# Will this change to a Trainium2 kernel pass its check?

The kernel runs 4 model parts in a row (moonenc, mixerb, ret350, qwenmoe) on the 8 cores of one Trainium2 chip. It is written with Tile and Bass and kept as a source tree under src/, which a build step joins into one file. The check builds it, runs it in the instruction-level simulator with the race detector on, and compares the outputs with a reference. The source before the change passes.

## The change

~~~diff
--- a/src/common/order.py
+++ b/src/common/order.py
@@ -1,9 +1,7 @@
 from concourse import mybir
 from src.common.types import ACT, BF16, F32
 WARM_COLUMNS, WARM_US = 512, 0.216
-def after(ctx, later, earlier, reason):
-    info = mybir.DependencyInfo(mybir.DependencyClass.Sync, mybir.DependencyReason.DATA)
-    ctx.tc.add_manual_dep(later.ins, earlier.ins.name, info, reason=reason)
+SYNC = mybir.DependencyInfo(mybir.DependencyClass.Sync, mybir.DependencyReason.DATA)
 def warm(ctx, bank, us):
     zero = ctx.held("zero")
     ps = ctx.mem.bank("warm", bank, [128, WARM_COLUMNS], F32)
--- a/src/common/stream.py
+++ b/src/common/stream.py
@@ -1,14 +1,18 @@
 from src.common.arena import bytes_of, round_up
-from src.common.order import after
+from src.common.order import SYNC
 PIECE = 512 * 1024
-RATE = 0.33e6
-FLIGHT = 3
-class Small:
-    def __init__(self, issue):
-        self.issue, self.last = issue, None
+RATE = 0.31e6
+FLIGHT = 4
+SEMAPHORES = 16
+STEP = 16
 class Load:
     def __init__(self, name, shape, dtype, last, parts):
         self.name, self.shape, self.dtype, self.last, self.parts = name, shape, dtype, last, parts
+        self.size = round_up(bytes_of(shape, dtype))
+class Small:
+    size = 0
+    def __init__(self, parts):
+        self.parts = parts
 def rows(name, key, kp, kt, cols, last, dtype, pick=lambda ap: ap, extra=None, order="(k p) n -> p k n"):
     step = max(1, PIECE // (kp * cols * 2))
     def parts(t, ins):
@@ -19,57 +23,57 @@
     return Load(name, [kp + 1 if extra else kp, kt, cols], dtype, last, parts)
 class Stream:
     def __init__(self, ctx, loads):
-        self.ctx, self.loads, self.tiles = ctx, loads, {}
-        self.pieces, self.next, self.issued = [], 0, []
-        self._place()
-    def _place(self):
-        at, self.at, self.before = 0, [], []
-        ring = self.ctx.mem.ring_bytes
-        spans = []
-        for load in self.loads:
-            if isinstance(load, Small):
-                self.at.append(0)
-                self.before.append([])
-                spans.append((0, 0))
-                continue
-            size = round_up(bytes_of(load.shape, load.dtype))
-            assert size <= ring, load.name
-            at = 0 if at + size > ring else at
+        self.ctx, self.loads, self.tiles, self.queue, self.next = ctx, loads, {}, [], 0
+        self.sems = [ctx.tc.alloc_semaphore(f"stream{k}") for k in range(SEMAPHORES)]
+        at, spans, self.at, self.before = 0, [], [], []
+        for load in loads:
+            assert load.size <= ctx.mem.ring_bytes
+            at = 0 if at + load.size > ctx.mem.ring_bytes else at
             self.at.append(at)
-            self.before.append([j for j, (a, b) in enumerate(spans) if a < at + size and at < b])
-            spans.append((at, at + size))
-            at += size
+            self.before.append([j for j, (a, b) in enumerate(spans) if a < at + load.size and at < b])
+            spans.append((at, at + load.size))
+            at += load.size
     def _refill(self, now):
-        k = self.next
-        if k == len(self.loads) or any(self.ctx.mem.place[self.loads[j].last] >= now for j in self.before[k]):
+        k, ctx = self.next, self.ctx
+        if k == len(self.loads) or any(ctx.mem.place[self.loads[j].last] >= now for j in self.before[k] if self.loads[j].size):
             return False
-        load = self.loads[k]
+        load, sem = self.loads[k], self.sems[k % SEMAPHORES]
+        if isinstance(load, Small):
+            pieces = load.parts(ctx)
+        else:
+            tile = self.tiles[load.name] = ctx.mem.ring_tile(load.name, load.shape, load.dtype, self.at[k])
+            pieces = [(tile, out, src) for out, src in load.parts(tile, ctx.ins)]
+        self.queue += [(sem, *piece) for piece in pieces]
         self.next += 1
-        if isinstance(load, Small):
-            self.pieces.append(load)
-            return True
-        tile = self.tiles[load.name] = self.ctx.mem.ring_tile(load.name, load.shape, load.dtype, self.at[k])
-        self.pieces += load.parts(tile, self.ctx.ins)
         return True
     def window(self, stage, us, gate=None):
-        left, now = us * RATE, self.ctx.mem.place[stage]
-        while left > 0 and (self.pieces or self._refill(now)):
-            piece = self.pieces.pop(0)
-            if isinstance(piece, Small):
-                piece.issue(self.ctx, self.ctx.nc.sync)
-                continue
-            out, src = piece
-            dma = self.ctx.nc.sync.dma_start(out=out, in_=src)
-            if gate is not None:
-                after(self.ctx, dma, gate, "weights stay behind the exchange")
-                gate = None
-            if len(self.issued) >= FLIGHT:
-                after(self.ctx, dma, self.issued[-FLIGHT], "few pieces in flight")
-            self.issued.append(dma)
-            size = 2 * out.shape[0]
-            for s in out.shape[1:]:
-                size *= s
-            left -= size
+        left, now, chosen = us * RATE, self.ctx.mem.place[stage], []
+        while left > 0 and (self.queue or self._refill(now)):
+            chosen.append(self.queue.pop(0))
+            left -= transfer(chosen[-1][2])
+        if not chosen:
+            return
+        tc, sp, done, count, issued = self.ctx.tc, self.ctx.nc.sync, {}, {}, []
+        with tc.tile_critical(name="stream", done=done) as section:
+            for sem, tile, out, src in chosen:
+                big = transfer(out) > PIECE // 8
+                if big and len(issued) >= FLIGHT:
+                    sp.wait_ge(*issued[-FLIGHT])
+                sp.dma_start(out=out, in_=src).then_inc(sem, STEP)
+                count.setdefault(sem.num, [sem, 0, {}])
+                count[sem.num][1] += STEP
+                count[sem.num][2][tile.name] = tile
+                if big:
+                    issued.append((sem, count[sem.num][1]))
+            for sem, total, tiles in count.values():
+                done[(sem, total)] = [t[:] for t in tiles.values()]
+        if gate is not None:
+            tc.add_manual_dep(section, gate.ins.name, SYNC, reason="weights stay behind the exchange")
     def __getitem__(self, name):
         return self.tiles[name]
+def transfer(ap):
+    size = 2 * ap.shape[0]
+    for s in ap.shape[1:]:
+        size *= s
+    return size
 
--- a/src/common/vectors.py
+++ b/src/common/vectors.py
@@ -4,14 +4,14 @@
 BANK = 6
 def buffers(first, last):
     return {"vectors.rows": (256, first, first), "vectors": (COUNT * 4, first, last)}
-def load(ctx, engine):
-    rows, at = ctx.tile("vectors.rows", [COUNT, 128], BF16), 0
-    ctx.kept["vectors.rows"] = rows
+def load(ctx):
+    rows, at, out = ctx.keep("vectors.rows", [COUNT, 128], BF16), 0, []
     for key, n in ROWS.items():
         src = ctx.ins[key].rearrange("(a z n) -> z a n", a=2, z=2) if n == 2 else ctx.ins[key].rearrange("(k p) -> k p", p=128)
         dst = rows[at : at + n].rearrange("z (a n) -> z a n", a=2) if n == 2 else rows[at : at + n]
-        engine.dma_start(out=dst, in_=src)
+        out.append((rows, dst, src))
         at += n
+    return out
 def turn(ctx):
     ps = ctx.mem.bank("vectors", BANK, [128, COUNT], BF16)
     ctx.nc.tensor.transpose(ps[:], ctx.held("vectors.rows")[:], ctx.held("ident")[:COUNT, :COUNT])
--- a/src/mixerb/prepare.py
+++ b/src/mixerb/prepare.py
@@ -4,18 +4,18 @@
 from src.mixerb.plan import LINES
 GAIN_T, BIAS_T, GAIN_C = range(3)
 BANK = 6
-def load(ctx, sp):
-    ins = ctx.ins
+def load(ctx):
+    ins, out = ctx.ins, []
     spread = ctx.keep("x.gain", [OWN, 3, WIDTH], BF16)
     for j, key in enumerate(("mixerb_g_t0", "mixerb_b_t0", "mixerb_g_c0")):
-        sp.dma_start(out=spread[:, j, :], in_=ins[key][:].partition_broadcast(OWN))
+        out.append((spread, spread[:, j, :], ins[key][:].partition_broadcast(OWN)))
     lines, at = ctx.tile("x.lines", [1, sum(n for _, _, n in LINES)], BF16), 0
     for name, key, n in LINES:
-        sp.dma_start(out=lines[:, at : at + n], in_=ins[key][None, :])
+        out.append((lines, lines[:, at : at + n], ins[key][None, :]))
         ctx.kept[f"x.{name}"] = lines[:, at : at + n]
         at += n
     btd = ctx.keep("x.btd", [1, OWN], BF16)
-    sp.dma_start(out=btd[:], in_=own_line(ins["mixerb_b_td0"], ctx.core(sp)))
+    return out + [(btd, btd[:], own_line(ins["mixerb_b_td0"], ctx.core(ctx.nc.sync)))]
 def turn(ctx):
     nc = ctx.nc
     ps = ctx.mem.bank("x.btd", BANK, [OWN, 1], F32)
--- a/src/moonenc/start.py
+++ b/src/moonenc/start.py
@@ -12,14 +12,14 @@
     raw = ctx.keep("m.turn.raw", [OWN, 2, TURNED // 2], BF16)
     for j, key in enumerate(("moonenc_cos", "moonenc_sin")):
         act.dma_start(out=raw[:, j, :], in_=own(ins[key], ctx.core(act)))
-def load_later(ctx, engine):
-    ins, gain = ctx.ins, ctx.held("m.gain")
+def load_later(ctx):
+    ins, gain, out = ctx.ins, ctx.held("m.gain"), []
     for j, (i, key) in enumerate(((0, "moonenc_g_m"), (1, "moonenc_g_a"), (1, "moonenc_g_m"))):
-        engine.dma_start(out=gain[:, j + 1, :], in_=ins[key][i : i + 1, :].partition_broadcast(OWN)[:, 0, :])
+        out.append((gain, gain[:, j + 1, :], ins[key][i : i + 1, :].partition_broadcast(OWN)[:, 0, :]))
     line = ctx.keep("m.line", [1, LAYERS, WIDTH], BF16)
-    engine.dma_start(out=line[:], in_=ins["moonenc_b_down"][None])
+    out.append((line, line[:], ins["moonenc_b_down"][None]))
     ctx.kept["m.hT.up"] = hT = ctx.tile("m.hT.up", [KP + 1, KT, OWN], BF16)
-    engine.dma_start(out=hT[KP : KP + 1, 0, :], in_=ctx.held("ones")[:1, :OWN])
+    return out + [(hT, hT[KP : KP + 1, 0, :], ctx.held("ones")[:1, :OWN])]
 def run(ctx):
     nc, raw, x = ctx.nc, ctx.held("m.turn.raw"), ctx.held("m.x")
     got = ctx.keep("m.got", [128, TILES, GOT], BF16)
--- a/src/qwenmoe/prepare.py
+++ b/src/qwenmoe/prepare.py
@@ -2,12 +2,14 @@
 from src.common.types import ACT, ALU, BF16
 from src.qwenmoe.config import COLS, FT, HALF, HEADS, MASKED, ROWS, TILES
 BANK = 6
-def load(ctx, engine):
+def load(ctx):
+    out = []
     raw = ctx.keep("q.raw", [128, 2, TILES, HEADS, HALF], BF16)
     for j, key in enumerate(("qwenmoe_cos", "qwenmoe_sin")):
         for a in range(HEADS):
-            engine.dma_start(out=raw[:, j, :, a, :], in_=ctx.ins[key].rearrange("(k p) n -> p k n", p=128))
-    engine.dma_start(out=ctx.keep("q.b_v", [1, COLS], BF16)[:], in_=ctx.ins["qwenmoe_b_v"][None, :])
+            out.append((raw, raw[:, j, :, a, :], ctx.ins[key].rearrange("(k p) n -> p k n", p=128)))
+    b_v = ctx.keep("q.b_v", [1, COLS], BF16)
+    return out + [(b_v, b_v[:], ctx.ins["qwenmoe_b_v"][None, :])]
 def tables(ctx):
     nc, raw = ctx.nc, ctx.held("q.raw")
     table = ctx.keep("q.cs", [128, 2, 8, TILES, 16], BF16)
--- a/src/ret350/tables.py
+++ b/src/ret350/tables.py
@@ -5,17 +5,18 @@
 BANK = 6
 def half(ctx, engine):
     return ctx.core(engine) % 2
-def load(ctx, sp):
-    nc = ctx.nc
+def load(ctx):
+    nc, out = ctx.nc, []
     raw = ctx.keep("r.raw", [128, 2, TILES, PAIRS], BF16)
     for j, key in enumerate(("ret350_cos", "ret350_sin")):
-        sp.dma_start(out=raw[:, j], in_=ctx.ins[key].rearrange("(k p) n -> p k n", p=128))
+        out.append((raw, raw[:, j], ctx.ins[key].rearrange("(k p) n -> p k n", p=128)))
     rate = ctx.keep("r.rate", [128, 1], BF16)
-    sp.dma_start(out=rate[:], in_=ctx.ins["ret350_log_decay"][:].partition_broadcast(128))
+    out.append((rate, rate[:], ctx.ins["ret350_log_decay"][:].partition_broadcast(128)))
     place = np.arange(ROWS).reshape(TILES, 16, 8).transpose(2, 0, 1).reshape(TILES, 128).T
     ahead = nc.inline_tensor(np.ascontiguousarray(np.stack([e * HALF - place for e in range(2)]).astype(np.float32)), name="first_query_minus_key")
     lead = ctx.keep("r.lead", [128, TILES], F32)
-    sp.dma_start(out=lead[:], in_=ahead[bass.ds(half(ctx, sp), 1)].rearrange("a p k -> (a p) k"))
+    out.append((lead, lead[:], ahead[bass.ds(half(ctx, nc.sync), 1)].rearrange("a p k -> (a p) k")))
+    return out
 def run(ctx):
     rotation(ctx)
     decay(ctx)
--- a/src/schedule.py
+++ b/src/schedule.py
@@ -11,6 +11,7 @@
 STAGES = moonenc_plan.STAGES + mixerb_plan.STAGES + ret350_plan.STAGES + qwenmoe_plan.STAGES
 def start(c):
     consts.make(c)
+    c.core(c.nc.sync)
     moonenc_start.load(c)
     c.stream.window("start", 11)
     warm(c, 7, 2.6)
@@ -57,7 +58,7 @@
     retain.send(c)
     tail.residual(c)
     tail.project(c)
-    c.stream.window("ret350.project", 24, c.gate)
+    c.stream.window("ret350.project", 28, c.gate)
     ret350_end.open_next(c)
     tail.up(c)
     qwenmoe_prepare.fold(c, "kq")
~~~

## Review

The change replaces single DMAs tracked by Tile with tile_critical sections on the sync queue using 16 manual semaphores. This asks how program in src/schedule.py is set up.

~~~text
$ cat -n src/schedule.py | sed -n '77,110p'
77	def program(tc, ins, outs):
78	    buffers = consts.buffers(STAGES[0], STAGES[-1]) | vectors.buffers(STAGES[0], STAGES[-1])
79	    buffers |= moonenc_plan.buffers() | mixerb_plan.buffers() | ret350_plan.buffers() | qwenmoe_plan.buffers()
80	    first, second = moonenc_plan.loads(0), moonenc_plan.loads(1)
81	    loads = first[:4] + [Small(moonenc_start.load_later), Small(vectors.load), Small(tables.load)] + first[4:]
82	    loads += [Small(mixerb_prepare.load)] + second + [Small(qwenmoe_prepare.load)]
83	    loads += mixerb_plan.loads() + ret350_plan.loads() + qwenmoe_plan.loads()
84	    ctx = Ctx(tc, ins, outs, STAGES, buffers, loads)
85	    with ctx.stack, tc.manual_schedule():
86	        for part in (start, moonenc, mixerb, ret350, qwenmoe):
87	            part(ctx)
~~~

The change relies on tile_critical with a done map. The documentation may state the contract of a critical section. Which pages mention tile_critical or manual semaphores?

~~~text
$ grep -rnE 'tile_critical|alloc_semaphore|critical' docs
(library or docs, not printed)
~~~

The docs grep pointed to docs/trainium-docs/programming-models/02-tile.md lines 118 to 173 on critical sections. The read asks what a section with done waits for and what its counts mean.

~~~text
$ cat -n docs/trainium-docs/programming-models/02-tile.md | sed -n '112,182p'
(library or docs, not printed)
~~~

The read asks how the moonenc plan lays out its loads, their last stages and the buffers of the small tiles.

~~~text
$ cat -n src/moonenc/plan.py | sed -n '1,70p'
1	from src.common.stream import rows
2	from src.common.types import BF16
3	from src.moonenc.config import GOT, HEADS, HEAD, HIDDEN, HT, KP, KT, LAYERS, OWN, TILES, TURNED, WIDTH
4	STAGES = ["start"] + [f"moonenc.{i}.{s}" for i in range(LAYERS) for s in ("qkv", "attend", "project", "mlp")] + ["moonenc.end"]
5	WIDE = "(p k) n -> p k n"
6	def buffers():
7	    first, last = "start", "moonenc.end"
8	    sizes = {
9	        "m.x": WIDTH * 2,
10	        "m.gain": 2 * LAYERS * WIDTH * 2,
11	        "m.line": LAYERS * WIDTH * 2,
12	        "m.turn": 2 * TURNED * 2,
13	        "m.turn.raw": TURNED * 2,
14	        "m.stats": 64,
15	        "m.diag": 256,
16	        "m.h": WIDTH * 2,
17	        "m.hT": KT * OWN * 2,
18	        "m.hT.up": KT * OWN * 2,
19	        "m.send": HEADS * 3 * HEAD * 2,
20	        "m.got": TILES * GOT * 2,
21	        "m.t1": HEADS * TURNED * 2,
22	        "m.t2": HEADS * TURNED * 2,
23	        "m.qT": TILES * 256,
24	        "m.kT": TILES * 256,
25	        "m.mixN": TILES * HEAD * 2,
26	        "m.mix": WIDTH * 2,
27	        "m.hid": HT * OWN * 2,
28	    }
29	    for k in range(2):
30	        sizes |= {f"m.negmax{k}": 64, f"m.diag{k}": 256, f"m.prob{k}": TILES * 256, f"m.rec{k}": 64}
31	    return {name: (size, first, last) for name, size in sizes.items()}
32	def loads(i):
33	    out, stage = [], f"moonenc.{i}."
34	    def pick(ap):
35	        return ap[i]
36	    for w in ("k", "q", "v"):
37	        out.append(rows(stage + w, f"moonenc_w_{w}", KP, KT, WIDTH, stage + "qkv", BF16, pick, order=WIDE))
38	    out.append(rows(stage + "o", "moonenc_w_o", KP, KT, WIDTH, stage + "project", BF16, pick, order=WIDE))
39	    out.append(rows(stage + "up", "moonenc_w_up", KP, KT, HIDDEN, stage + "mlp", BF16, pick, lambda ins: ins["moonenc_b_up"][i : i + 1, :], WIDE))
40	    out.append(rows(stage + "down", "moonenc_w_down", 128, HT, WIDTH, stage + "mlp", BF16, pick))
41	    return out
~~~

The schedule lists Small loads from moonenc_start. The read asks which tiles start.py writes and reads around load_later, including m.hT.up and ones.

~~~text
$ cat -n src/moonenc/start.py | sed -n '1,60p'
1	from src.common.order import warm
2	from src.common.rows import own
3	from src.common.types import ACT, ALU, BF16, F32
4	from src.moonenc.config import GOT, KP, KT, LAYERS, OWN, TILES, TURNED, WIDTH
5	X_BANK, WARM_BANK = 0, 7
6	def load(ctx):
7	    act, ins = ctx.nc.scalar, ctx.ins
8	    x = ctx.keep("m.x", [OWN, WIDTH], BF16)
9	    act.dma_start(out=x[:], in_=own(ins["moonenc_x"], ctx.core(act)))
10	    gain = ctx.keep("m.gain", [OWN, 2 * LAYERS, WIDTH], BF16)
11	    act.dma_start(out=gain[:, 0, :], in_=ins["moonenc_g_a"][0:1, :].partition_broadcast(OWN)[:, 0, :])
12	    raw = ctx.keep("m.turn.raw", [OWN, 2, TURNED // 2], BF16)
13	    for j, key in enumerate(("moonenc_cos", "moonenc_sin")):
14	        act.dma_start(out=raw[:, j, :], in_=own(ins[key], ctx.core(act)))
15	def load_later(ctx, engine):
16	    ins, gain = ctx.ins, ctx.held("m.gain")
17	    for j, (i, key) in enumerate(((0, "moonenc_g_m"), (1, "moonenc_g_a"), (1, "moonenc_g_m"))):
18	        engine.dma_start(out=gain[:, j + 1, :], in_=ins[key][i : i + 1, :].partition_broadcast(OWN)[:, 0, :])
19	    line = ctx.keep("m.line", [1, LAYERS, WIDTH], BF16)
20	    engine.dma_start(out=line[:], in_=ins["moonenc_b_down"][None])
21	    ctx.kept["m.hT.up"] = hT = ctx.tile("m.hT.up", [KP + 1, KT, OWN], BF16)
22	    engine.dma_start(out=hT[KP : KP + 1, 0, :], in_=ctx.held("ones")[:1, :OWN])
23	def run(ctx):
24	    nc, raw, x = ctx.nc, ctx.held("m.turn.raw"), ctx.held("m.x")
25	    got = ctx.keep("m.got", [128, TILES, GOT], BF16)
26	    nc.vector.memset(got[:, :, GOT - 1 :], 1.0)
27	    ctx.net.open(got[:, :, : GOT - 1])
28	    ident = ctx.held("ident")
29	    res = ctx.kept["m.res"] = ctx.mem.bank("m.res", X_BANK, [OWN, WIDTH], F32)
30	    nc.tensor.matmul(res[:], ident[:OWN, :OWN], x[:], start=True, stop=False, skip_group_check=True)
31	    warm(ctx, WARM_BANK, 1.0)
32	    turn = ctx.keep("m.turn", [OWN, 2, TURNED // 2, 2], BF16)
33	    for k in range(2):
34	        nc.scalar.activation(turn[:, 0, :, k], raw[:, 0, :], ACT.Copy)
35	        nc.scalar.activation(turn[:, 1, :, k], raw[:, 1, :], ACT.Copy, scale=-1.0 if k == 0 else 1.0)
~~~

The earlier lines did not show the piece sizes. The read asks how rows builds its pieces and what the extra argument adds in src/common/stream.py.

~~~text
$ cat -n src/common/stream.py | sed -n '1,76p'
1	from src.common.arena import bytes_of, round_up
2	from src.common.order import after
3	PIECE = 512 * 1024
4	RATE = 0.33e6
5	FLIGHT = 3
6	class Small:
7	    def __init__(self, issue):
8	        self.issue, self.last = issue, None
9	class Load:
10	    def __init__(self, name, shape, dtype, last, parts):
11	        self.name, self.shape, self.dtype, self.last, self.parts = name, shape, dtype, last, parts
12	def rows(name, key, kp, kt, cols, last, dtype, pick=lambda ap: ap, extra=None, order="(k p) n -> p k n"):
13	    step = max(1, PIECE // (kp * cols * 2))
14	    def parts(t, ins):
15	        src = pick(ins[key]).rearrange(order, p=kp)
16	        cuts = [(k, min(k + step, kt)) for k in range(0, kt, step)]
17	        out = [(t[:kp, a:b, :], src[:, a:b, :]) for a, b in cuts]
18	        return out + ([(t[kp : kp + 1, 0, :], extra(ins))] if extra else [])
19	    return Load(name, [kp + 1 if extra else kp, kt, cols], dtype, last, parts)
20	class Stream:
21	    def __init__(self, ctx, loads):
22	        self.ctx, self.loads, self.tiles = ctx, loads, {}
23	        self.pieces, self.next, self.issued = [], 0, []
24	        self._place()
25	    def _place(self):
26	        at, self.at, self.before = 0, [], []
27	        ring = self.ctx.mem.ring_bytes
28	        spans = []
29	        for load in self.loads:
30	            if isinstance(load, Small):
31	                self.at.append(0)
32	                self.before.append([])
33	                spans.append((0, 0))
34	                continue
35	            size = round_up(bytes_of(load.shape, load.dtype))
36	            assert size <= ring, load.name
37	            at = 0 if at + size > ring else at
38	            self.at.append(at)
39	            self.before.append([j for j, (a, b) in enumerate(spans) if a < at + size and at < b])
40	            spans.append((at, at + size))
41	            at += size
42	    def _refill(self, now):
43	        k = self.next
44	        if k == len(self.loads) or any(self.ctx.mem.place[self.loads[j].last] >= now for j in self.before[k]):
45	            return False
46	        load = self.loads[k]
47	        self.next += 1
48	        if isinstance(load, Small):
49	            self.pieces.append(load)
50	            return True
51	        tile = self.tiles[load.name] = self.ctx.mem.ring_tile(load.name, load.shape, load.dtype, self.at[k])
52	        self.pieces += load.parts(tile, self.ctx.ins)
53	        return True
54	    def window(self, stage, us, gate=None):
55	        left, now = us * RATE, self.ctx.mem.place[stage]
56	        while left > 0 and (self.pieces or self._refill(now)):
57	            piece = self.pieces.pop(0)
58	            if isinstance(piece, Small):
59	                piece.issue(self.ctx, self.ctx.nc.sync)
60	                continue
61	            out, src = piece
62	            dma = self.ctx.nc.sync.dma_start(out=out, in_=src)
63	            if gate is not None:
64	                after(self.ctx, dma, gate, "weights stay behind the exchange")
65	                gate = None
66	            if len(self.issued) >= FLIGHT:
67	                after(self.ctx, dma, self.issued[-FLIGHT], "few pieces in flight")
68	            self.issued.append(dma)
69	            size = 2 * out.shape[0]
70	            for s in out.shape[1:]:
71	                size *= s
72	            left -= size
73	    def __getitem__(self, name):
74	        return self.tiles[name]
~~~

The docs showed that done counts from entry, adds the entry count to waits, and keeps the drains when a written tensor is left out; the tile ones is read by load_later and not listed. Hazards named: an intermediate wait inside a window met by later pieces on one semaphore; the unlisted tile ones. The tile ones is the source of one DMA of load_later. Which lines of src create, write and read ones?

~~~text
$ grep -rnE '"ones"|ones =' src
src/qwenmoe/attend.py:30:            accumulate(self.nc, self.st[:, t, :], [(self.ctx.held("ones")[:], self.diag[:])], start=False)
src/qwenmoe/qkv.py:23:        pairs = [(ctx.held("ones")[:1, :], ctx.held("q.b_v")[:])]
src/mixerb/tokens.py:23:    nc, w, got, ones = ctx.nc, ctx.stream, ctx.held("x.got"), ctx.held("ones")
src/mixerb/channels.py:9:    nc, ones, ident, x = ctx.nc, ctx.held("ones"), ctx.held("ident"), ctx.held("x.keep")
src/mixerb/channels.py:19:    nc, ones, x1 = ctx.nc, ctx.held("ones"), ctx.held("x.x1")
src/mixerb/channels.py:33:    nc, ones, res, hid = ctx.nc, ctx.held("ones"), ctx.held("x.res"), ctx.held("x.hid")
src/mixerb/prepare.py:22:    nc.tensor.matmul(ps[:], ctx.held("x.btd")[:], ctx.held("ones")[:1, :1], start=True, stop=True)
src/common/flip.py:11:    rows, ones = x.shape[0], ctx.held("ones")
src/common/consts.py:2:BUFFERS = {"ident": 256, "ones": 256, "ones32": 512, "neg_half": 64, "twos": 64, "zero": 1024, "preload": 64}
src/common/consts.py:9:    ones = ctx.keep("ones", [128, 128], BF16)
src/common/norms.py:28:    ones, twos = ctx.held("ones"), ctx.held("twos")
src/moonenc/tail.py:16:    nc, w, res, ones = ctx.nc, ctx.stream, ctx.held("m.res"), ctx.held("ones")
src/moonenc/start.py:22:    engine.dma_start(out=hT[KP : KP + 1, 0, :], in_=ctx.held("ones")[:1, :OWN])
src/moonenc/attend.py:37:            self.nc.tensor.matmul(self.st[j][:, lo:hi, :], self.ctx.held("ones")[:], wide, start=False, stop=True, skip_group_check=True)
~~~

The grep on ones showed one creation in src/common/consts.py. In stream.py several pieces of one load share a semaphore. Which lines of the docs speak of a wait below the total on a semaphore that several DMAs increment?

~~~text
$ grep -rnE 'DMAs? .*(same|one|share[sd]?|own) semaphore|semaphore.*(in flight|per DMA|each DMA)|race.*semaphore|wait_ge.*DMA' docs/trainium-docs
(library or docs, not printed)
~~~

The sizes fix the piece counts and decide which pieces count as big. What sizes do the loads have in the plans?

~~~text
$ grep -rnE 'rows\(|Load\(|^(ROWS|OWN|TILES|WIDTH|HIDDEN|KP|KT|PAIRS|COLS|HEADS|HALF|COUNT|FT|HT)' src
src/qwenmoe/config.py:1:ROWS, OWN, TILES = 256, 32, 2
src/qwenmoe/config.py:2:WIDTH = 2048
src/qwenmoe/config.py:3:FT = 8
src/qwenmoe/config.py:4:HEADS, HEAD, HALF = 2, 128, 64
src/qwenmoe/config.py:5:COLS = 256
src/qwenmoe/plan.py:33:        return rows("qwenmoe." + name, "qwenmoe_w_" + name, 128, 2 * FT, COLS, last, BF16)
src/qwenmoe/prepare.py:31:                fold_rows(ctx, dst, view(raw[:, k, :]), gain[:, k : k + 1], view(raw[:, FT + k, :]), gain[:, FT + k : FT + k + 1])
src/mixerb/config.py:1:OWN, TILES = 80, 5
src/mixerb/config.py:2:WIDTH, KT = 768, 6
src/mixerb/config.py:6:HIDDEN, HT = 3072, 24
src/mixerb/plan.py:39:        rows("mixerb.tu", "mixerb_w_tu0", 128, TILES, TOKEN_HIDDEN, tokens, BF16),
src/mixerb/plan.py:40:        rows("mixerb.td", "mixerb_w_td0", 128, TT, 640, tokens, BF16),
src/mixerb/plan.py:41:        rows("mixerb.up", "mixerb_w_c0up", 128, KT, HIDDEN, up, BF16),
src/mixerb/plan.py:42:        rows("mixerb.down", "mixerb_w_c0down", 128, HT, WIDTH, down, BF16),
src/ret350/config.py:1:ROWS, OWN, TILES = 512, 64, 4
src/ret350/config.py:2:WIDTH, KT = 1024, 8
src/ret350/config.py:6:PAIRS = 128
src/ret350/config.py:7:HALF = 256
src/ret350/config.py:8:HIDDEN, HT = 2048, 16
src/ret350/plan.py:53:        return rows("ret350." + name, "ret350_w_" + name, 128, kt, cols, last, BF16)
src/ret350/fold.py:13:                fold_rows(ctx, *args, view(raw[:, FT + k, :]), gain[:, FT + k : FT + k + 1])
src/ret350/fold.py:15:                scale_rows(ctx, *args)
src/common/stream.py:12:def rows(name, key, kp, kt, cols, last, dtype, pick=lambda ap: ap, extra=None, order="(k p) n -> p k n"):
src/common/stream.py:19:    return Load(name, [kp + 1 if extra else kp, kt, cols], dtype, last, parts)
src/common/vectors.py:2:ROWS = {"ret350_g_a": 8, "ret350_g_m": 8, "qwenmoe_g_a": 16, "qwenmoe_b_q": 2, "qwenmoe_b_k": 2}
src/common/vectors.py:3:COUNT = sum(ROWS.values())
src/common/fold.py:2:def scale_rows(ctx, out, w, gain):
src/common/fold.py:4:def fold_rows(ctx, out, w, gain, again, gain_again):
src/moonenc/config.py:3:ROWS, OWN, TILES = 640, 80, 5
src/moonenc/config.py:4:WIDTH, HEADS, HEAD = 416, 8, 52
src/moonenc/config.py:5:KP, KT = 104, 4
src/moonenc/config.py:6:HIDDEN, HT = 1664, 13
src/moonenc/tail.py:26:            accumulate(nc, ps[:, m - m0, :], [(up[rows(k), k, 128 * m : 128 * (m + 1)], hT[rows(k), k, :]) for k in range(KT)])
src/moonenc/plan.py:37:        out.append(rows(stage + w, f"moonenc_w_{w}", KP, KT, WIDTH, stage + "qkv", BF16, pick, order=WIDE))
src/moonenc/plan.py:38:    out.append(rows(stage + "o", "moonenc_w_o", KP, KT, WIDTH, stage + "project", BF16, pick, order=WIDE))
src/moonenc/plan.py:39:    out.append(rows(stage + "up", "moonenc_w_up", KP, KT, HIDDEN, stage + "mlp", BF16, pick, lambda ins: ins["moonenc_b_up"][i : i + 1, :], WIDE))
src/moonenc/plan.py:40:    out.append(rows(stage + "down", "moonenc_w_down", 128, HT, WIDTH, stage + "mlp", BF16, pick))
~~~

Sizes: KP 104, WIDTH 416, HIDDEN 1664 and KT 4 give one piece of 104*4*416*2 = 346112 bytes for k and four such pieces for moonenc up, all four on one semaphore. The table sizes show raw pieces of 128*4*128*2 = 131072 bytes, which count as big. The docs grep pointed to docs/trainium-docs/engines/05-dma-engines.md line 152 on two DMAs in flight sharing a semaphore. What does it say?

~~~text
$ cat -n docs/trainium-docs/engines/05-dma-engines.md | sed -n '147,166p'
(library or docs, not printed)
~~~

Beside the semaphore question the tile ones remains: it is unlisted in done. How does src/common/consts.py write it, and on which engine?

~~~text
$ grep -rnE 'memset|nc\.|keep' src/common/consts.py
6:    v, pool = ctx.nc.vector, ctx.nc.gpsimd
7:    zero = ctx.keep("zero", [128, 512], BF16)
8:    v.memset(zero[:], 0.0)
9:    ones = ctx.keep("ones", [128, 128], BF16)
10:    v.memset(ones[:], 1.0)
11:    ident = ctx.keep("ident", [128, 128], BF16)
13:    half = ctx.keep("neg_half", [128, 1], F32)
14:    v.memset(half[:], -0.5)
15:    twos = ctx.keep("twos", [128, 1], BF16)
16:    v.memset(twos[:], 2.0)
17:    ones32 = ctx.keep("ones32", [64, 128], F32)
18:    v.memset(ones32[:], 1.0)
~~~

The lines of consts.py show ones written by the vector engine. The detector's rule stays unread. The question for the check is whether a wait on a shared, partial count is reported.

## Verdict

1. The change replaces DMAs on Tile's own semaphores, with Sync edges between pieces (stream.py 62-68), by done= sections with one semaphore per load and a count below the total in wait_ge.
2. Window start has 11*0.31e6 = 3.41e6 bytes. Its first big pieces are k, q, v, o (104*4*416*2 = 346112 each), three gains (80*416*2 = 66560, above 65536), then cos and sin (128*4*128*2 = 131072).
3. For sin, issued[-4] is the first gain: wait_ge(stream4, 16). Two more gains, m.line and the m.hT.up row already stand on stream4, total 5*16 = 80. Their increments can meet 16 first. The same happens for up's four pieces. The DMA page, line 152, says two DMAs in flight on one semaphore do this.
4. Data edges use the total per section: with done=, code traced after the section that conflicts with what its body does to a listed tile, such as a ring read, is held until the value listed for that tile is reached (Tile page, line 153). If an earlier section lists the same semaphore, the body's increments on it are held back until that section's count is full (line 157).
5. ones is read and unlisted, though the vector engine writes it (consts.py 10). Drains are likely kept in that section, with a warning. Whether they block is open, but no exchange is traced before that window.
6. Ring placement and the order of gated windows were not worked through with offsets; open, weighed low. The detector's rule was unread. Step 3 weighs most: likely a semaphore race.

Forecast: semaphore race.

## The check

~~~text
tile_stack_moonenc_mixerb_ret350_qwenmoe.py: 42 modules, 1350 lines
E   concourse.bass_interp.WorkerRaceCondition: Worker process crashed during simulation: 1 (exit code 1), 2 (exit code 1), 3 (exit code 1), 4 (exit code 1), 5 (exit code 1), 6 (exit code 1), 7 (exit code 1), 8 (exit code 1)
E   Worker 1 raised bass_rust.SemaphoreRace: SP (I-159) waits for semaphore $105 stream4 >= 16, which can be met by SP (I-144) (incremented it to 16) and also by SP (I-150) (incremented it to 80): on hardware the wait may pass after either.
E   (The other workers' errors are in this exception's `raised`, and on stderr.)
1 failed
~~~

## Finding the cause

The check raised a SemaphoreRace on stream4 between counts 16 and 80, as the piece order gave. Does check.log also print a warning about drains or about a tile left out of done, such as ones?

~~~text
$ grep -rnE '[Ww]arn|drain|left out|done=|ones|SemaphoreRace' check.log
1:WARNING: tile_critical section (traced at src/common/stream.py:57) still waits and drains, because done= leaves out ones_2_104
30:bass_rust.SemaphoreRace: SP (I-159) waits for semaphore $105 stream4 >= 16, which can be met by SP (I-144) (incremented it to 16) and also by SP (I-150) (incremented it to 80): on hardware the wait may pass after either.
44:bass_rust.SemaphoreRace: SP (I-159) waits for semaphore $105 stream4 >= 16, which can be met by SP (I-144) (incremented it to 16) and also by SP (I-150) (incremented it to 80): on hardware the wait may pass after either.
58:bass_rust.SemaphoreRace: SP (I-159) waits for semaphore $105 stream4 >= 16, which can be met by SP (I-144) (incremented it to 16) and also by SP (I-150) (incremented it to 80): on hardware the wait may pass after either.
72:bass_rust.SemaphoreRace: SP (I-159) waits for semaphore $105 stream4 >= 16, which can be met by SP (I-144) (incremented it to 16) and also by SP (I-150) (incremented it to 80): on hardware the wait may pass after either.
86:bass_rust.SemaphoreRace: SP (I-159) waits for semaphore $105 stream4 >= 16, which can be met by SP (I-144) (incremented it to 16) and also by SP (I-150) (incremented it to 80): on hardware the wait may pass after either.
100:bass_rust.SemaphoreRace: SP (I-159) waits for semaphore $105 stream4 >= 16, which can be met by SP (I-144) (incremented it to 16) and also by SP (I-150) (incremented it to 80): on hardware the wait may pass after either.
114:bass_rust.SemaphoreRace: SP (I-159) waits for semaphore $105 stream4 >= 16, which can be met by SP (I-144) (incremented it to 16) and also by SP (I-150) (incremented it to 80): on hardware the wait may pass after either.
128:bass_rust.SemaphoreRace: SP (I-159) waits for semaphore $105 stream4 >= 16, which can be met by SP (I-144) (incremented it to 16) and also by SP (I-150) (incremented it to 80): on hardware the wait may pass after either.
143:E   Worker 1 raised bass_rust.SemaphoreRace: SP (I-159) waits for semaphore $105 stream4 >= 16, which can be met by SP (I-144) (incremented it to 16) and also by SP (I-150) (incremented it to 80): on hardware the wait may pass after either.
146:WARNING  concourse:_compat.py:1116 tile_critical section (traced at src/common/stream.py:57) still waits and drains, because done= leaves out ones_2_104
~~~

The file src/common/stream.py now holds the change. Which lines hand a semaphore to each piece and sum the counts?

~~~text
$ cat -n src/common/stream.py | sed -n '1,79p'
1	from src.common.arena import bytes_of, round_up
2	from src.common.order import SYNC
3	PIECE = 512 * 1024
4	RATE = 0.31e6
5	FLIGHT = 4
6	SEMAPHORES = 16
7	STEP = 16
8	class Load:
9	    def __init__(self, name, shape, dtype, last, parts):
10	        self.name, self.shape, self.dtype, self.last, self.parts = name, shape, dtype, last, parts
11	        self.size = round_up(bytes_of(shape, dtype))
12	class Small:
13	    size = 0
14	    def __init__(self, parts):
15	        self.parts = parts
16	def rows(name, key, kp, kt, cols, last, dtype, pick=lambda ap: ap, extra=None, order="(k p) n -> p k n"):
17	    step = max(1, PIECE // (kp * cols * 2))
18	    def parts(t, ins):
19	        src = pick(ins[key]).rearrange(order, p=kp)
20	        cuts = [(k, min(k + step, kt)) for k in range(0, kt, step)]
21	        out = [(t[:kp, a:b, :], src[:, a:b, :]) for a, b in cuts]
22	        return out + ([(t[kp : kp + 1, 0, :], extra(ins))] if extra else [])
23	    return Load(name, [kp + 1 if extra else kp, kt, cols], dtype, last, parts)
24	class Stream:
25	    def __init__(self, ctx, loads):
26	        self.ctx, self.loads, self.tiles, self.queue, self.next = ctx, loads, {}, [], 0
27	        self.sems = [ctx.tc.alloc_semaphore(f"stream{k}") for k in range(SEMAPHORES)]
28	        at, spans, self.at, self.before = 0, [], [], []
29	        for load in loads:
30	            assert load.size <= ctx.mem.ring_bytes
31	            at = 0 if at + load.size > ctx.mem.ring_bytes else at
32	            self.at.append(at)
33	            self.before.append([j for j, (a, b) in enumerate(spans) if a < at + load.size and at < b])
34	            spans.append((at, at + load.size))
35	            at += load.size
36	    def _refill(self, now):
37	        k, ctx = self.next, self.ctx
38	        if k == len(self.loads) or any(ctx.mem.place[self.loads[j].last] >= now for j in self.before[k] if self.loads[j].size):
39	            return False
40	        load, sem = self.loads[k], self.sems[k % SEMAPHORES]
41	        if isinstance(load, Small):
42	            pieces = load.parts(ctx)
43	        else:
44	            tile = self.tiles[load.name] = ctx.mem.ring_tile(load.name, load.shape, load.dtype, self.at[k])
45	            pieces = [(tile, out, src) for out, src in load.parts(tile, ctx.ins)]
46	        self.queue += [(sem, *piece) for piece in pieces]
47	        self.next += 1
48	        return True
49	    def window(self, stage, us, gate=None):
50	        left, now, chosen = us * RATE, self.ctx.mem.place[stage], []
51	        while left > 0 and (self.queue or self._refill(now)):
52	            chosen.append(self.queue.pop(0))
53	            left -= transfer(chosen[-1][2])
54	        if not chosen:
55	            return
56	        tc, sp, done, count, issued = self.ctx.tc, self.ctx.nc.sync, {}, {}, []
57	        with tc.tile_critical(name="stream", done=done) as section:
58	            for sem, tile, out, src in chosen:
59	                big = transfer(out) > PIECE // 8
60	                if big and len(issued) >= FLIGHT:
61	                    sp.wait_ge(*issued[-FLIGHT])
62	                sp.dma_start(out=out, in_=src).then_inc(sem, STEP)
63	                count.setdefault(sem.num, [sem, 0, {}])
64	                count[sem.num][1] += STEP
65	                count[sem.num][2][tile.name] = tile
66	                if big:
67	                    issued.append((sem, count[sem.num][1]))
68	            for sem, total, tiles in count.values():
69	                done[(sem, total)] = [t[:] for t in tiles.values()]
70	        if gate is not None:
71	            tc.add_manual_dep(section, gate.ins.name, SYNC, reason="weights stay behind the exchange")
72	    def __getitem__(self, name):
73	        return self.tiles[name]
74	def transfer(ap):
75	    size = 2 * ap.shape[0]
76	    for s in ap.shape[1:]:
77	        size *= s
78	    return size
~~~

The log shows a warning that the section keeps its drains because ones is left out of done, and the failure itself is the race on stream4. Stream.py line 40 gives one semaphore to a whole load. The question is whether the wait of line 61 passes the detector once each big piece has its own semaphore.

The message names SP's wait for stream4 >= 16, which two DMAs can meet: I-144 at 16 and I-150 at 80. The stream4 of this wait belongs to loads[4], the Small of moonenc_start.load_later, since stream.py line 40 of the change picks the semaphore by load. Its five DMAs (three gains, m.line, the m.hT.up row) add 5*16 = 80. A gain moves 80*416*2 = 66560 bytes, above PIECE // 8 = 65536, so it counts as big. The wait for the first gain (line 61) comes before sin, when all five are issued, and each DMA adds by its engines, so later ones can bring the count to 16. The pieces of up share one semaphore in the same way, and those of down share another. The patch gives big pieces fifteen semaphores in turn; small pieces share the sixteenth, which no wait in the body uses.

~~~diff
--- a/src/common/stream.py
+++ b/src/common/stream.py
@@ -24,7 +24,7 @@
 class Stream:
     def __init__(self, ctx, loads):
         self.ctx, self.loads, self.tiles, self.queue, self.next = ctx, loads, {}, [], 0
-        self.sems = [ctx.tc.alloc_semaphore(f"stream{k}") for k in range(SEMAPHORES)]
+        self.sems, self.turn = [ctx.tc.alloc_semaphore(f"stream{k}") for k in range(SEMAPHORES)], 0
         at, spans, self.at, self.before = 0, [], [], []
         for load in loads:
             assert load.size <= ctx.mem.ring_bytes
@@ -37,26 +37,28 @@
         k, ctx = self.next, self.ctx
         if k == len(self.loads) or any(ctx.mem.place[self.loads[j].last] >= now for j in self.before[k] if self.loads[j].size):
             return False
-        load, sem = self.loads[k], self.sems[k % SEMAPHORES]
+        load = self.loads[k]
         if isinstance(load, Small):
             pieces = load.parts(ctx)
         else:
             tile = self.tiles[load.name] = ctx.mem.ring_tile(load.name, load.shape, load.dtype, self.at[k])
             pieces = [(tile, out, src) for out, src in load.parts(tile, ctx.ins)]
-        self.queue += [(sem, *piece) for piece in pieces]
+        self.queue += pieces
         self.next += 1
         return True
     def window(self, stage, us, gate=None):
         left, now, chosen = us * RATE, self.ctx.mem.place[stage], []
         while left > 0 and (self.queue or self._refill(now)):
             chosen.append(self.queue.pop(0))
-            left -= transfer(chosen[-1][2])
+            left -= transfer(chosen[-1][1])
         if not chosen:
             return
         tc, sp, done, count, issued = self.ctx.tc, self.ctx.nc.sync, {}, {}, []
         with tc.tile_critical(name="stream", done=done) as section:
-            for sem, tile, out, src in chosen:
+            for tile, out, src in chosen:
                 big = transfer(out) > PIECE // 8
+                sem = self.sems[self.turn % (SEMAPHORES - 1)] if big else self.sems[-1]
+                self.turn += big
                 if big and len(issued) >= FLIGHT:
                     sp.wait_ge(*issued[-FLIGHT])
                 sp.dma_start(out=out, in_=src).then_inc(sem, STEP)
~~~

The check likely passes. A semaphore comes round again after fifteen big pieces, and within a section SP has by then waited for its earlier piece, because the flight is four; each wait then has one DMA that can meet it. The warning about ones likely stays.

~~~text
tile_stack_moonenc_mixerb_ret350_qwenmoe.py: 42 modules, 1352 lines
Relative error of output 0 in the simulator: 5.793e-03
Relative error of output 1 in the simulator: 6.543e-03
Relative error of output 2 in the simulator: 9.213e-03
Relative error of output 3 in the simulator: 9.960e-03
1 passed
~~~

The fix was run again with one part left out at a time (lines of the changed kernel):
- src/common/stream.py:27: needed; without it: E   AttributeError: 'common_stream__Stream' object has no attribute 'turn'
- src/common/stream.py:40: not needed, the check passes without it.
- src/common/stream.py:46: needed; without it: E   ValueError: too many values to unpack (expected 3)
- src/common/stream.py:53: not needed, the check passes without it.
- src/common/stream.py:58: needed; without it: E   ValueError: not enough values to unpack (expected 4, got 3)
- src/common/stream.py:60: needed; without it: E   UnboundLocalError: cannot access local variable 'sem' where it is not associated with a value

What is left of the fix, which passes:

~~~diff
--- a/src/common/stream.py
+++ b/src/common/stream.py
@@ -24,7 +24,7 @@
 class Stream:
     def __init__(self, ctx, loads):
         self.ctx, self.loads, self.tiles, self.queue, self.next = ctx, loads, {}, [], 0
-        self.sems = [ctx.tc.alloc_semaphore(f"stream{k}") for k in range(SEMAPHORES)]
+        self.sems, self.turn = [ctx.tc.alloc_semaphore(f"stream{k}") for k in range(SEMAPHORES)], 0
         at, spans, self.at, self.before = 0, [], [], []
         for load in loads:
             assert load.size <= ctx.mem.ring_bytes
@@ -43,7 +43,7 @@
         else:
             tile = self.tiles[load.name] = ctx.mem.ring_tile(load.name, load.shape, load.dtype, self.at[k])
             pieces = [(tile, out, src) for out, src in load.parts(tile, ctx.ins)]
-        self.queue += [(sem, *piece) for piece in pieces]
+        self.queue += pieces
         self.next += 1
         return True
     def window(self, stage, us, gate=None):
@@ -55,8 +55,10 @@
             return
         tc, sp, done, count, issued = self.ctx.tc, self.ctx.nc.sync, {}, {}, []
         with tc.tile_critical(name="stream", done=done) as section:
-            for sem, tile, out, src in chosen:
+            for tile, out, src in chosen:
                 big = transfer(out) > PIECE // 8
+                sem = self.sems[self.turn % (SEMAPHORES - 1)] if big else self.sems[-1]
+                self.turn += big
                 if big and len(issued) >= FLIGHT:
                     sp.wait_ge(*issued[-FLIGHT])
                 sp.dma_start(out=out, in_=src).then_inc(sem, STEP)
~~~

## Why

In src/common/stream.py the change chose a semaphore per load, so the five DMAs of moonenc_start.load_later (three gains, m.line and the m.hT.up row) all incremented stream4, to 80. The section also waited for stream4 >= 16. The first run raised SemaphoreRace: I-144, which brought it to 16, and I-150, which brought it to 80, could both meet that wait. The run that passed gave big pieces fifteen semaphores in turn and small ones the sixteenth, on which the body has no wait. The runs do not test the two halves of that split apart.

In these runs, a wait below the total on a semaphore that later DMAs, already issued, also incremented failed, and sections whose waited pieces took semaphores in turn passed.

Read before the verdict: src/schedule.py:77-110, docs/trainium-docs/programming-models/02-tile.md:112-182, src/moonenc/plan.py:1-70, src/moonenc/start.py:1-60, src/common/stream.py:1-76, docs/trainium-docs/engines/05-dma-engines.md:147-166.
